# Will this change to a Trainium2 kernel pass its check?

The kernel runs 3 model parts in a row (loftr, citri, dsdec) on the 8 cores of one Trainium2 chip. It is written with Tile and Bass and kept as a source tree under src/, which a build step joins into one file. The check builds it, runs it in the instruction-level simulator with the race detector on, and compares the outputs with a reference. The source before the change passes.

## The change

~~~diff
--- a/src/citri/down.py
+++ b/src/citri/down.py
@@ -3,7 +3,7 @@
 from src.citri.plan import WDOWN
 from src.common import stream
 from src.common.gemm import block, product
-from src.common.ops import AF, OP, spread
+from src.common.ops import AF, OP
 W, BANK = 14, 5
 def begin(k, n):
     a = k.a
@@ -43,15 +43,6 @@
         nc.scalar.wait_ge(k.pe, n.pe + i + 1)
         nc.scalar.activation(out=a.psend[:, o, :], in_=out, func=AF.Identity, bias=a.vc2[:, at:at + 1]).then_inc(k.act, 1)
     return n._replace(pe=n.pe + len(blocks), act=n.act + len(blocks))
-def rest(k, n):
-    pool, a = k.nc.gpsimd, k.a
-    pool.wait_ge(k.dve, n.dve)
-    pool.wait_ge(k.pair.parts, HALF)
-    pool.tensor_tensor(a.yT[:], a.precv[:], spread(a.gl[:, 2, :], 2, 128), OP.mult).then_inc(k.pool, 1)
-    pool.wait_ge(k.pool, n.pool + 1)
-    z = a.yT[:].rearrange("p (h b) t -> p h b t", h=2)
-    pool.tensor_tensor(z, z, spread(a.y0o[:], 1, 2), OP.add).then_inc(k.pool, 1)
-    return n._replace(pool=n.pool + 2)
 def own(k, n, blocks):
     for o in blocks:
         ins = product(k, k.a.f32(6 + o // 4)[:, o % 4 * 128:o % 4 * 128 + 128], ((block(k.a.wdown, i, o), k.a.hid2[:, i, 0, 0:128]) for i in range(8)))
@@ -59,11 +50,20 @@
             ins.then_inc(k.pe, 1)
             n = n._replace(pe=n.pe + 1)
     return n
-def gated(k, n, pe, pool):
+def scaled(k, n, pe):
+    for o in range(8):
+        k.nc.scalar.wait_ge(k.pe, pe - 1 + o // 4)
+        k.nc.scalar.mul(k.a.yT[:, o, :], k.a.f32(6 + o // 4)[:, o % 4 * 128:o % 4 * 128 + 128], k.a.gl[:, 2, o:o + 1]).then_inc(k.act, 1)
+    return n._replace(act=n.act + 8)
+def gated(k, n, act):
     nc, a = k.nc, k.a
-    nc.vector.wait_ge(k.pool, pool)
+    nc.vector.wait_ge(k.pair.parts, HALF)
     for o in range(8):
-        nc.vector.wait_ge(k.pe, pe - 1 + o // 4)
-        nc.vector.scalar_tensor_tensor(a.y1T[:, o, :], a.f32(6 + o // 4)[:, o % 4 * 128:o % 4 * 128 + 128], a.gl[:, 2, o:o + 1], a.yT[:, o, :], OP.mult, OP.add).then_inc(k.dve, 1)
-    return n._replace(dve=n.dve + 8)
+        nc.vector.scalar_tensor_tensor(a.y1T[:, o, :], a.precv[:, o, :], a.gl[:, 2, o:o + 1], a.y0o[:, o % 4, :], OP.mult, OP.add).then_inc(k.dve, 1)
+    nc.vector.wait_ge(k.act, act)
+    for h in range(2):
+        s = slice(4 * h, 4 * h + 4)
+        nc.vector.wait_ge(k.dve, n.dve + 4 * h + 4)
+        nc.vector.tensor_tensor(a.y1T[:, s, :], a.y1T[:, s, :], a.yT[:, s, :], OP.add).then_inc(k.dve, 1)
+    return n._replace(dve=n.dve + 10)
 
--- a/src/citri/load.py
+++ b/src/citri/load.py
@@ -10,6 +10,7 @@
 def taps(k, n):
     k.nc.tensor.wait_ge(k.small.taps, 16)
     k.nc.tensor.wait_ge(k.act, n.act)
+    k.nc.tensor.wait_ge(k.dve, n.dve)
     return consts.turn(k, n, k.a.vr2, 88, 7, k.a.vc2[:, 0:88])
 def columns(k, n):
     k.nc.tensor.wait_ge(k.small.citri, 112)
--- a/src/citri/out.py
+++ b/src/citri/out.py
@@ -1,7 +1,7 @@
 def turn(k, n, dve, mark):
     nc, a = k.nc, k.a
     for b in range(8):
-        nc.tensor.wait_ge(k.dve, dve - 7 + b)
+        nc.tensor.wait_ge(k.dve, dve - 1 + b // 4)
         ins = nc.tensor.transpose(a.bf(6)[:, b * 128:b * 128 + 128], a.y1T[:, b, :], a.ident[:])
     ins.then_inc(k.pe, 1)
     nc.scalar.wait_ge(k.pe, n.pe + 1)
--- a/src/citri/plan.py
+++ b/src/citri/plan.py
@@ -1,8 +1,8 @@
-WUP, WDOWN, WSQ, WEX = 4, 6, 7, 8
+WUP, WDOWN, WSQ, WEX = 11, 13, 14, 15
 DENSE = (
-    "ones10 vc2 diag wup wdown wsq wex vr3 vc3 csb cs turn ub mu2 c2 c2q rs3 gb2 hid2 pat wq3 qs qpad whose "
+    "ones10 vc2 diag wup wdown wsq wex vr3 vc3 csb cs turn ub mu2 c2 c2q rs3 gb2 hid2 pat wq3 rot lat2 lat3 lat4 lat5 latT2 qs qpad whose "
 )
 PAIR = (
-    "ident brow pat y0o gb2 h3p psend vc2 wup wdown wsq ysb wgate wupg wuk wukT wkv lat0 lat1 lat2 lat3 lat4 lat5 rot latT0 latT1 "
+    "ident brow pat y0o gb2 h3p psend vc2 wdown wsq ysb wuk wukT wkv lat3 lat4 lat5 latT3 latT4 latT5 "
 )
 
--- a/src/common/arena.py
+++ b/src/common/arena.py
@@ -47,18 +47,18 @@
 ]
 W1 = [("wk", [128, 4, 512], BF), ("wv", [128, 4, 512], BF), ("wq", [128, 4, 512], BF), ("wo", [128, 4, 512], BF)]
 W1B = [("wdown", [128, 8, 1024], BF)]
+W1C = [("wupg", [128, 16, 384], BF)]
 W2 = [("wmup", [128, 4, 1024], BF), ("wmdown", [128, 8, 512], BF)]
 W2B = [("wgate", [128, 16, 384], BF), ("hidall", [128, 8, 144], BF), ("fall", [128, 8, 96], BF)]
 W3 = [("wup", [128, 8, 1024], BF)]
 W3B = [(f"wuv{b}", [128, 2048], BF) for b in range(4)]
-W4 = [("wupg", [128, 16, 384], BF)]
+W4 = [(f"latT{b}", [128, 4, 512], BF) for b in range(3)]
 DIAG = [("diag", [128, 8, 11, 128], BF)]
-DIAGB = [(f"latT{b}", [128, 4, 512], BF) for b in range(6)]
-OWN = [("wq3", [128, 16, 384], BF), ("wsq", [128, 8, 128], BF), ("wex", [128, 1024], BF), *((f"lat{b}", [128, 4, 512], BF) for b in range(6)),
+DIAGB = [("wq3", [128, 16, 384], BF), ("wo3", [128, 16, 256], BF)]
+DIAGC = [("wdown3", [128, 24, 256], BF)]
+OWN = [*((f"latT{b}", [128, 4, 512], BF) for b in range(3, 6)), ("wsq", [128, 8, 128], BF), ("wex", [128, 1024], BF), *((f"lat{b}", [128, 4, 512], BF) for b in range(6)),
        ("rot", [128, 6, 4, 64], BF),
        ("wkv", [128, 16, 72], BF), ("wuk", [128, 4, 2, 128], BF), ("wukT", [128, 2, 512], BF)]
-LATE = [("wdown3", [128, 24, 256], BF)]
-LATE2 = [("wo3", [128, 16, 256], BF)]
 def plan():
     spots, marks = {}, {}
     def put(mark, base, items, room=None):
@@ -75,15 +75,16 @@
     put("act3b", c, ACT3B, 12832)
     e = put("w1", d, W1)
     put("w1b", d, W1B, e - d)
+    put("w1c", d, W1C, e - d)
     f = put("w2", e, W2)
     put("w2b", e, W2B, f - e)
     h = put("w3", f, W3)
     put("w3b", f, W3B, h - f)
     f = put("w4", h, W4)
-    g = max(put("diag", f, DIAG), put("diagb", f, DIAGB))
+    g = put("diag", f, DIAG)
+    put("diagb", f, DIAGB, g - f)
+    put("diagc", f, DIAGC, 12288)
     put("own", g, OWN)
-    put("late", g, LATE, 12288)
-    put("late2", spots["rot"][0], LATE2, 9472)
     return spots, marks
 class Arena:
     def __init__(self, nc):
--- a/src/common/exchange.py
+++ b/src/common/exchange.py
@@ -1,7 +1,9 @@
 from src.common.cores import CHIP_ARMS, engines, target
 EVERY = [list(range(8))]
-def broadcast(tc, *moves):
+def broadcast(tc, *moves, before=None):
     with tc.collective(replica_groups=EVERY, shared_outs=[dst for dst, _, _ in moves], sems=len(moves)) as cc:
+        if before:
+            before()
         incs = [cc.remote_dma_broadcast_einops(dst, src, remote_sem=recv, **pattern) for (dst, src, pattern), recv in zip(moves, cc.sems)]
         for (dst, _, _), recv, inc in zip(moves, cc.sems, incs):
             cc.wait_inc(recv, inc, acquire=[dst])
--- a/src/dsdec/cache.py
+++ b/src/dsdec/cache.py
@@ -13,7 +13,7 @@
         for h in range(2):
             k.nc.tensor.wait_ge(*((k.dve, dve) if h else (k.act, act)))
             if h == 0:
-                stream.wait(k.nc.tensor, k, LAT + first + i)
+                stream.wait(k.nc.tensor, k, LAT[first + i])
             cols = [slice(128 * (2 * h + c), 128 * (2 * h + c) + 128) for c in range(2)]
             transposes.turn(k, pair[h], ((k.a.lat[first + i][:, j, cols[c]], c * 512 + j * 128) for c in range(2) for j in range(4))).then_inc(k.pe, 1)
     return n._replace(pe=n.pe + 2 * len(banks))
--- a/src/dsdec/load.py
+++ b/src/dsdec/load.py
@@ -4,18 +4,17 @@
     return tile[:, :, 0:352], k.ins["dsdec_w_" + name].rearrange("(b p) c -> p b c", p=128), ()
 def values(k, b):
     return k.a.wuv[b][:], k.ins["dsdec_w_uv"].rearrange("(b p) h e -> p b (h e)", p=128)[:, b], ()
-def second(k):
-    a, ins = k.a, k.ins
-    return [(a.wq3[:], ins["dsdec_w_q"].rearrange("(b p) c -> p b c", p=128), ()), (a.wuk[:], ins["dsdec_w_uk"].rearrange("(b p) h e -> p b h e", p=128), ()),
-            *(cache(k, b) for b in range(2))]
-def rest(k):
-    return [*(cache(k, b) for b in range(2, 6)), (k.a.rot[:], k.ins["dsdec_rot_past"].rearrange("b (p j) c -> p b j c", p=128), ())]
+def keys(k):
+    return k.a.wuk[:], k.ins["dsdec_w_uk"].rearrange("(b p) h e -> p b h e", p=128), ()
+def second(k, conv):
+    return [(k.a.wq3[:], k.ins["dsdec_w_q"].rearrange("(b p) c -> p b c", p=128), ((k.pe, conv),)),
+            (k.a.rot[:], k.ins["dsdec_rot_past"].rearrange("b (p j) c -> p b j c", p=128), ())]
 def latent(k):
     k.nc.sync.dma_start(out=k.a.wkv[:], in_=k.ins["dsdec_w_kv"].rearrange("(b p) c -> p b c", p=128)).then_inc(k.small.latent, 16)
 def third(k):
-    return [columns_of(k, k.a.wgate, "gate"), columns_of(k, k.a.wupg, "up")]
+    return [*(values(k, b) for b in range(4)), columns_of(k, k.a.wgate, "gate")]
 def fourth(k):
-    return [*(values(k, b) for b in range(4)), (k.a.wo3[:], k.ins["dsdec_w_o"].rearrange("(b p) c -> p b c", p=128), ())]
+    return [(k.a.wo3[:], k.ins["dsdec_w_o"].rearrange("(b p) c -> p b c", p=128), ()), columns_of(k, k.a.wupg, "up")]
 def sixth(k):
     w = k.ins["dsdec_w_down"].rearrange("(r i) c -> i r c", r=8)
     t = k.a.wdown3[:].rearrange("p (r o) c -> p r o c", o=3)
--- a/src/dsdec/plan.py
+++ b/src/dsdec/plan.py
@@ -1,11 +1,10 @@
-WQ, WUK, LAT, ROT, WGATE, WUP, WUV, WO, WDOWN = 9, 10, 11, 17, 18, 19, 20, 24, 25
+LAT, WUK, WQ, ROT, WUV, WGATE, WO, WUP, WDOWN = (1, 2, 3, 5, 6, 7), 8, 16, 17, 18, 22, 23, 24, 25
 GATE = (
-    "ident eps e2r sq sqb vc2 gl wex x3f x3 x3q xg vc3 r3 r3c ones10 wq3 wkv qn qr turn wukT rot rotT lat2 lat3 lat4 lat5 latT2 latT3 latT4 latT5 wgate wupg "
-    "wdown hid2 precv yT y0o y1T "
+    "ident eps e2r sq sqb vc2 gl wex x3f x3 x3q xg vc3 r3 r3c ones10 wq3 wkv qn qr turn wukT rot rotT wuv0 wuv1 wuv2 wuv3 wgate wdown hid2 precv yT y0o y1T "
 )
 ATTEND = (
     "ones5 ident eps qall qpad kvall latn lsq gc krt turn latT0 latT1 latT2 latT3 latT4 latT5 rotT newT P smx dg PT whose pn PTn lat0 lat1 lat2 lat3 lat4 lat5 ctxT wuv0 wuv1 wuv2 "
-    "wuv3 wo3 fall "
+    "wuv3 wo3 wupg fall "
 )
 PROJECT = (
     "ones5 wo3 mixall "
--- a/src/dsdec/query.py
+++ b/src/dsdec/query.py
@@ -57,7 +57,7 @@
     nc.vector.wait_ge(k.pe, n.pe + 2)
     nc.vector.tensor_copy(qs[0:64, 8:10], a.f32(0)[0:64, 0:96].rearrange("p (i s b) -> p i s b", i=2, s=8)).then_inc(mark, 1)
     return n._replace(pe=n.pe + 2)
-def scatter(k):
+def scatter(k, before):
     exchange.broadcast(k.tc, (k.a.kvall[:], k.a.kvs[:], dict(rearrange="R (S b) c -> S b R c")),
-                       (k.a.qall[:].rearrange("p r i b -> p r (i b)"), k.a.qs[:].rearrange("p s i b -> p (s i b)"), dict(rearrange="R p (S f) -> S p R f")))
+                       (k.a.qall[:].rearrange("p r i b -> p r (i b)"), k.a.qs[:].rearrange("p s i b -> p (s i b)"), dict(rearrange="R p (S f) -> S p R f")), before=before)
 
--- a/src/dsdec/vectors.py
+++ b/src/dsdec/vectors.py
@@ -35,8 +35,7 @@
         for i in range(3):
             k.nc.vector.memset(a.whose[32 * i:32 * i + 32, t, 3 * t + i:3 * t + i + 1], 1.0).then_inc(k.dve, 1)
     return n._replace(dve=n.dve + 7, pool=n.pool + 2)
-def pads(k, n):
-    for t in (k.a.wgate, k.a.wupg):
-        k.nc.gpsimd.memset(t[:, :, 352:384], 0.0).then_inc(k.pool, 1)
-    return n._replace(pool=n.pool + 2)
+def pad(k, n, w):
+    k.nc.gpsimd.memset(w[:, :, 352:384], 0.0).then_inc(k.pool, 1)
+    return n._replace(pool=n.pool + 1)
 
--- a/src/loftr/load.py
+++ b/src/loftr/load.py
@@ -1,6 +1,7 @@
 import concourse.bass as bass
 from src.citri import load as citri
 from src.common import consts, stream
+from src.dsdec import load as cache
 from src.dsdec import vectors as dsdec
 from src.loftr.plan import WQ
 def weights(k, *names):
@@ -28,7 +29,7 @@
     bias(sp, k.small.loftr, 3, "b_o")
     consts.rows(sp, k.small.loftr, a.vr1b, [ins["loftr_" + v] for v in ("g_m", "b_m", "b_mup", "b_mdown")])
     sp.wait_ge(k.small.values, 32)
-    stream.run(k, WQ, weights(k, "w_q", "w_o"))
+    stream.run(k, WQ, [*weights(k, "w_q"), *(cache.cache(k, b) for b in range(2))])
     citri.vectors(k)
     dsdec.vectors(k)
 def columns(k, n):
--- a/src/loftr/plan.py
+++ b/src/loftr/plan.py
@@ -1,7 +1,7 @@
-WQ, WO, WMUP, WMDOWN = range(4)
+WQ, WO, WMUP, WMDOWN = 0, 4, 9, 10
 STATE = (
-    "ident ones5 ones10 ones11 e0 eps edge x vr1 vr1b brow vc1 xh st1 mv1 rs1 hT neg ek kk vv qT sn sd wk wv wq wo vr2 vr2b vc2 gl vr3 "
-    "gc csb "
+    "ident ones5 ones10 ones11 e0 eps edge x vr1 vr1b brow vc1 xh st1 mv1 rs1 hT neg ek kk vv qT sn sd wk wv wq vr2 vr2b vc2 gl vr3 "
+    "gc csb lat0 lat1 latT0 latT1 "
 )
 DENSE = (
     "ident e0 eps edge sall sn sd qT neg mixT x brow wo x1b ones5 mu1 c1 c1q rs2 h2 gb1 vc1 wmup hid1 wmdown y0c y0o "
--- a/src/schedule.py
+++ b/src/schedule.py
@@ -28,23 +28,28 @@
         n = kv.activate(k, n, p.pe)
         n = kv.state(k, n, k.mark.state)
         n = query.project(k, n)
+        n = cache.latents(k, n, 0, ((2, 3, 0), (6, 7, 0)))
         n = load2.taps(k, n)
         n = load2.columns(k, n)
         n = load.columns(k, n)
         n = consts.means(k, n)
         n = state.blank(k, n)
-        consts.warm(k, 3, 24)
         close(k, n, "state")
     return n
 def second(k, n):
     a = k.a
-    with section(k, "dense", "0123", plan1.DENSE + plan2.DENSE, ("h3", 1, "h3 wuk lat0 lat1", "4567"), ("y0r", 3, "y0r")):
+    with section(k, "dense", "0123", plan1.DENSE + plan2.DENSE, ("h3", 1, "h3 wuk", "4567"), ("y0r", 3, "y0r")):
         stream.behind(k, 1)
         n = vectors.columns(k, n)
         n = mlp.bias(k, n)
         n = norm2.bias(k, n)
         n = conv.diagonals(k, n, range(8))
         n = down.begin(k, n)
+        stream.run(k, plan3.LAT[2], [load3.cache(k, 2)])
+        stream.run(k, plan1.WO, load.weights(k, "w_o"))
+        stream.run(k, plan3.LAT[3], [*(load3.cache(k, b) for b in range(3, 6)), load3.keys(k)])
+        n = cache.latents(k, n, 2, ((1, 6, 0),))
+        consts.warm(k, 5, 16)
         n = state.total(k, n)
         n = query.mix(k, n)
         n = o = oproj.run(k, n)
@@ -62,18 +67,17 @@
         k.nc.vector.wait_ge(k.dve, n.dve)
         k.nc.vector.nop().then_inc(k.mark.h3, 1)
         n = u = up.run(k, n, True)
-        stream.run(k, plan3.WQ, load3.second(k))
+        stream.run(k, plan3.WQ, load3.second(k, c))
         close(k, n, "dense")
     k.tc.no_sync_barrier()
     return n, [u.act - 3 + b for b in range(4)]
 def half(k, n, free):
-    with section(k, "pair", "0123", plan2.PAIR, ("gate", 3, "e2s hid2", "4567")):
+    with section(k, "pair", "0123", plan2.PAIR, ("gate", 3, "e2s hid2 wup wgate", "4567")):
         stream.behind(k, 2)
         load3.latent(k)
-        stream.run(k, plan3.LAT + 2, load3.rest(k))
-        n = vectors.pads(k, n)
+        n = vectors.pad(k, n, k.a.wgate)
         n = cache.keys(k, n, 4)
-        n = cache.latents(k, n, 0, ((6, 7, 0), (6, 7, 1)))
+        n = cache.latents(k, n, 3, ((6, 7, 0), (5, 4, 0), (6, 7, 1)))
         before = n.act
         n = up.run(k, n, False, free, down.rows(k, n, before))
         n = n._replace(pe=n.pe + 1)
@@ -88,32 +92,28 @@
     a = k.a
     with section(k, "gate", "01234567", plan3.GATE, ("kvs", 1, "kvs"), ("qs", 2, "qs"), ("y1r", 1, "y1r")):
         stream.behind(k, 3)
-        stream.run(k, plan3.WGATE, load3.third(k))
+        stream.run(k, plan3.WUV, load3.third(k))
         n = down.own(k, n, range(6))
         n = gate.excite(k, n)
-        pool = down.rest(k, n).pool
         n = w = down.own(k, n, range(6, 8))
         n = gate.forward(k, n)
         n = f = query3.norm(k, n)
-        n = q = query3.project(k, n, f, k.mark.kvs)
+        n = h = down.scaled(k, n, w.pe)
+        n = query3.project(k, n, f, k.mark.kvs)
         n = query3.absorb(k, n, k.mark.qs)
         k.nc.tensor.wait_ge(k.mark.qs, 2)
-        n = g = down.gated(k, n._replace(pool=pool), w.pe, pool)
-        n = r = cache.rotary(k, n, (1, 2, 3))
-        n = s = cache.latents(k, n, 2, ((4, 5, 0),))
-        spots = ((0, 1, 0, r.dve - 1), (2, 3, r.act, r.dve))
-        before = n.pe
-        n = cache.copied(k, cache.turned(k, n, 3, spots), 3, spots, before)
-        n = cache.latents(k, n, 5, ((4, 5, 0),))
+        n = g = down.gated(k, n, h.act)
+        n = cache.rotary(k, n, (1, 2, 3))
         n = out2.turn(k, n, g.dve, k.mark.y1r)
         close(k, n, "gate")
     return n
 def fourth(k, n):
     with section(k, "attend", "0123456", plan3.ATTEND, ("mixs", 1, "mixs")):
         stream.behind(k, 4)
-        stream.run(k, plan3.WUV, load3.fourth(k))
+        stream.run(k, plan3.WO, load3.fourth(k))
         n = p = scores.pack(k, n)
         n = final.blank(k, n)
+        n = vectors.pad(k, n, k.a.wupg)
         k.nc.tensor.wait_ge(k.act, p.act)
         k.nc.tensor.wait_ge(k.dve, p.dve)
         n = u = scores.past(k, n, 0, range(5))
@@ -153,8 +153,9 @@
     gate.gather(k)
     stream.release(k)
     pair.parts(k, n)
-    n = third(k, n)
-    query3.scatter(k)
+    got = []
+    query3.scatter(k, lambda: got.append(third(k, n)))
+    (n,) = got
     stream.release(k)
     with solo(k, "rows1", k.y1[:, :], a.y1r[:]):
         rows.send(k, out2.places(k, k.y1), k.far.y1, k.sent.y1)
~~~

## Review

Nothing has been printed beyond the change itself, which moves tiles in src/common/arena.py, reorders streamed weights and replaces down.rest by down.scaled. Which sections, weights and stream positions does src/schedule.py order in its first 80 lines before the change?

~~~text
$ cat -n src/schedule.py | sed -n '1,80p'
1	from src.citri import conv, down, gate, pair, up
2	from src.citri import load as load2
3	from src.citri import norm as norm2
4	from src.citri import out as out2
5	from src.citri import plan as plan2
6	from src.common import consts, rows, stream
7	from src.common.kernel import START
8	from src.common.sections import close, section, solo
9	from src.dsdec import cache, context, final, latent, scores, vectors, weights
10	from src.dsdec import down as down3
11	from src.dsdec import load as load3
12	from src.dsdec import mlp as mlp3
13	from src.dsdec import oproj as oproj3
14	from src.dsdec import plan as plan3
15	from src.dsdec import query as query3
16	from src.loftr import kv, load, mlp, norm, oproj, out, query, state
17	from src.loftr import plan as plan1
18	def first(k):
19	    with section(k, "state", "01234567", plan1.STATE, ("state", 4, "ssend")):
20	        load.start(k)
21	        n = consts.fixed(k, START)
22	        k.nc.tensor.wait_ge(k.dve, 1)
23	        consts.warm(k, 3, 60)
24	        n, ready = norm.run(k, n)
25	        n = p = kv.project(k, n, ready)
26	        consts.warm(k, 5, 12)
27	        n = kv.counts(k, n)
28	        n = kv.activate(k, n, p.pe)
29	        n = kv.state(k, n, k.mark.state)
30	        n = query.project(k, n)
31	        n = load2.taps(k, n)
32	        n = load2.columns(k, n)
33	        n = load.columns(k, n)
34	        n = consts.means(k, n)
35	        n = state.blank(k, n)
36	        consts.warm(k, 3, 24)
37	        close(k, n, "state")
38	    return n
39	def second(k, n):
40	    a = k.a
41	    with section(k, "dense", "0123", plan1.DENSE + plan2.DENSE, ("h3", 1, "h3 wuk lat0 lat1", "4567"), ("y0r", 3, "y0r")):
42	        stream.behind(k, 1)
43	        n = vectors.columns(k, n)
44	        n = mlp.bias(k, n)
45	        n = norm2.bias(k, n)
46	        n = conv.diagonals(k, n, range(8))
47	        n = down.begin(k, n)
48	        n = state.total(k, n)
49	        n = query.mix(k, n)
50	        n = o = oproj.run(k, n)
51	        n = mlp.norm(k, n)
52	        n = mlp.up(k, n)
53	        n = vectors.turn(k, n)
54	        n = mlp.down(k, n)
55	        stream.run(k, plan1.WMUP, load.weights(k, "w_mup", "w_mdown"))
56	        stream.run(k, plan2.WUP, load2.second(k, o.pe))
57	        n, ready = conv.edges(k, n)
58	        n = conv.run(k, n, ready, lambda n: out.copy(k, out.turn(k, n), n.pe + 1, k.mark.y0r))
59	        c = n.pe
60	        n = vectors.blank(k, n)
61	        n = norm2.run(k, n, c)
62	        k.nc.vector.wait_ge(k.dve, n.dve)
63	        k.nc.vector.nop().then_inc(k.mark.h3, 1)
64	        n = u = up.run(k, n, True)
65	        stream.run(k, plan3.WQ, load3.second(k))
66	        close(k, n, "dense")
67	    k.tc.no_sync_barrier()
68	    return n, [u.act - 3 + b for b in range(4)]
69	def half(k, n, free):
70	    with section(k, "pair", "0123", plan2.PAIR, ("gate", 3, "e2s hid2", "4567")):
71	        stream.behind(k, 2)
72	        load3.latent(k)
73	        stream.run(k, plan3.LAT + 2, load3.rest(k))
74	        n = vectors.pads(k, n)
75	        n = cache.keys(k, n, 4)
76	        n = cache.latents(k, n, 0, ((6, 7, 0), (6, 7, 1)))
77	        before = n.act
78	        n = up.run(k, n, False, free, down.rows(k, n, before))
79	        n = n._replace(pe=n.pe + 1)
80	        n = gate.sums(k, n, k.mark.gate)
~~~

What do the lines of src/common/stream.py look like?

~~~text
$ grep -rnE '.*' src/common/stream.py
1:from src.common.kernel import RING
2:def run(k, first, loads):
3:    sp = k.nc.sync
4:    for i, (out, src, credits) in enumerate(loads, first):
5:        if i >= RING:
6:            sp.wait_ge(k.ring[i % RING], 16 * (i // RING))
7:        for sem, value in credits:
8:            sp.wait_ge(sem, value)
9:        sp.dma_start(out=out, in_=src).then_inc(k.ring[i % RING], 16)
10:def landed(k, i):
11:    return k.ring[i % RING], 16 * (i // RING + 1)
12:def wait(engine, k, i):
13:    engine.wait_ge(*landed(k, i))
14:def release(k):
15:    k.tc.no_sync_barrier()
16:    k.nc.gpsimd.nop().then_inc(k.go, 1)
17:    k.tc.no_sync_barrier()
18:def behind(k, i):
19:    k.nc.sync.wait_ge(k.go, i)
~~~

src/common/stream.py line 19 makes the sync queue wait on go; src/schedule.py lines 42 and 71 call it in the dense and pair sections. How do the latent loads get turned in src/dsdec/cache.py, and which semaphores guard the PSUM banks and latT copies there?

~~~text
$ grep -rnE '.*' src/dsdec/cache.py
1:from src.common import stream
2:from src.dsdec.plan import LAT, ROT, WUK
3:from src.common import transposes
4:def keys(k, n, bank):
5:    nc, a = k.nc, k.a
6:    stream.wait(nc.tensor, k, WUK)
7:    transposes.turn(k, bank, ((a.wuk[:, c, h, :], h * 512 + c * 128) for h in range(2) for c in range(4))).then_inc(k.pe, 1)
8:    nc.vector.wait_ge(k.pe, n.pe + 1)
9:    nc.vector.tensor_copy(a.wukT[:].rearrange("p h c -> p (h c)"), a.bf(bank)).then_inc(k.dve, 1)
10:    return n._replace(pe=n.pe + 1, dve=n.dve + 1)
11:def turned(k, n, first, banks):
12:    for i, (*pair, act, dve) in enumerate(banks):
13:        for h in range(2):
14:            k.nc.tensor.wait_ge(*((k.dve, dve) if h else (k.act, act)))
15:            if h == 0:
16:                stream.wait(k.nc.tensor, k, LAT + first + i)
17:            cols = [slice(128 * (2 * h + c), 128 * (2 * h + c) + 128) for c in range(2)]
18:            transposes.turn(k, pair[h], ((k.a.lat[first + i][:, j, cols[c]], c * 512 + j * 128) for c in range(2) for j in range(4))).then_inc(k.pe, 1)
19:    return n._replace(pe=n.pe + 2 * len(banks))
20:def copied(k, n, first, banks, pe):
21:    nc = k.nc
22:    for i, (*pair, _, _) in enumerate(banks):
23:        for h, (engine, copy, sem) in enumerate(((nc.scalar, nc.scalar.copy, k.act), (nc.vector, nc.vector.tensor_copy, k.dve))):
24:            engine.wait_ge(k.pe, pe + 2 * i + h + 1)
25:            copy(k.a.latT[first + i][:, 2 * h:2 * h + 2, :].rearrange("p c s -> p (c s)"), k.a.bf(pair[h])).then_inc(sem, 1)
26:    return n._replace(act=n.act + len(banks), dve=n.dve + len(banks))
27:def latents(k, n, first, banks):
28:    banks = [(x, y, n.act + left, n.dve + left) for x, y, left in banks]
29:    return copied(k, turned(k, n, first, banks), first, banks, n.pe)
30:def rotary(k, n, banks):
31:    nc, a = k.nc, k.a
32:    stream.wait(nc.tensor, k, ROT)
33:    for i in range(3):
34:        bank = a.bf(banks[i])
35:        transposes.turn(k, banks[i], ((a.rot[:, 2 * i + b, j, :], b * 512 + j * 128) for b in range(2) for j in range(4))).then_inc(k.pe, 1)
36:        engine, copy, sem = ((nc.scalar, nc.scalar.copy, k.act) if i == 1 else (nc.vector, nc.vector.tensor_copy, k.dve))
37:        engine.wait_ge(k.pe, n.pe + i + 1)
38:        copy(a.rotT[:, 2 * i:2 * i + 2, :].rearrange("p b s -> p (b s)"), bank[0:64, :]).then_inc(sem, 1)
39:    return n._replace(pe=n.pe + 3, act=n.act + 1, dve=n.dve + 2)
~~~

src/dsdec/cache.py lines 14 and 16 wait on act, dve and the load for banks 2, 3, 6, 7 in the state section. Hazards to settle are those banks, bank 5 in the pair section, banks 1, 5, 6 in dense, overlaps of wupg, wuv, wq3, gl ordering in scaled and the nested collective. What reads which bank in kv.state, and by which semaphore?

~~~text
$ cat -n src/loftr/kv.py | sed -n '1,50p'
1	from src.common.ops import AF, OP
2	from src.loftr.config import TILES
3	from src.common.gemm import product
4	KEYS, VALUES = (2, 3), (6, 7)
5	def project(k, n, ready):
6	    nc, a = k.nc, k.a
7	    for i, (w, sem, banks) in enumerate(((a.wk, k.small.keys, KEYS), (a.wv, k.small.values, VALUES))):
8	        for t, (first, m) in enumerate(TILES):
9	            out = a.f32(banks[t])[:m, :]
10	            product(k, out, [(a.e0[:, 0:m], a.brow[:, i, :], (sem, 32))] +
11	                    [(a.hT[:, b, first:first + m], w[:, b, :], *[ready[t][b]] * (i == 0)) for b in range(4)]).then_inc(k.pe, 1)
12	    return n._replace(pe=n.pe + 4)
13	def counts(k, n):
14	    k.nc.vector.wait_ge(k.small.edge, 16)
15	    for t, (first, m) in enumerate(TILES):
16	        k.nc.vector.tensor_copy(k.a.vv[:m, t, :, 64:65], k.a.edge[:m, t:t + 1].unsqueeze(1).broadcast_to([m, 4, 1])).then_inc(k.dve, 1)
17	    return n._replace(dve=n.dve + 2)
18	def activate(k, n, pe):
19	    nc, a = k.nc, k.a
20	    keys = [a.f32(KEYS[t])[:m, :] for t, (_, m) in enumerate(TILES)]
21	    for t, (first, m) in enumerate(TILES):
22	        nc.vector.wait_ge(k.pe, pe - 3 + t)
23	        nc.vector.tensor_scalar(a.neg[:m, t, :], keys[t], 0.0, None, OP.min).then_inc(k.dve, 1)
24	        nc.scalar.wait_ge(k.dve, n.dve + t + 1)
25	        nc.scalar.activation(out=a.ek[:m, t, :], in_=a.neg[:m, t, :], func=AF.Exp).then_inc(k.act, 1)
26	    nc.scalar.wait_ge(k.small.edge, 16)
27	    for t, (first, m) in enumerate(TILES):
28	        nc.vector.wait_ge(k.act, n.act + t + 1)
29	        nc.vector.scalar_tensor_tensor(a.kk[:m, t, :], keys[t], 0.0, a.ek[:m, t, :], OP.max, OP.add).then_inc(k.dve, 1)
30	        v = a.f32(VALUES[t])[:m, :].rearrange("p (g c) -> p g c", g=4)
31	        mask = a.edge[:m, t:t + 1]
32	        nc.scalar.wait_ge(k.pe, pe - 1 + t)
33	        nc.scalar.activation(out=a.vv[:m, t, :, 0:64], in_=v[:, :, 0:64], func=AF.Copy, scale=mask).then_inc(k.act, 1)
34	        nc.scalar.activation(out=a.vv[:m, t, :, 65:129], in_=v[:, :, 64:128], func=AF.Copy, scale=mask).then_inc(k.act, 1)
35	    return n._replace(act=n.act + 6, dve=n.dve + 4)
36	def state(k, n, mark):
37	    nc, a = k.nc, k.a
38	    nc.tensor.wait_ge(k.dve, n.dve)
39	    nc.tensor.wait_ge(k.act, n.act)
40	    for h in range(2):
41	        for g in (2 * h, 2 * h + 1):
42	            out = a.f32(h)[:, (g % 2) * 129:(g % 2) * 129 + 129]
43	            ins = product(k, out, ((a.kk[:m, t, g * 128:g * 128 + 128], a.vv[:m, t, g, :]) for t, (_, m) in enumerate(TILES)))
44	        ins.then_inc(k.pe, 1)
45	        p = a.f32(h)[:, 0:258].rearrange("p (g c) -> p g c", g=2)
46	        nc.scalar.wait_ge(k.pe, n.pe + h + 1)
47	        nc.scalar.activation(out=a.ssend[0:64, 2 * h:2 * h + 2, :], in_=p[0:64, :, 0:65], func=AF.Copy).then_inc(mark, 1)
48	        nc.vector.wait_ge(k.pe, n.pe + h + 1)
49	        nc.vector.tensor_copy(a.ssend[64:128, 2 * h:2 * h + 2, :], p[64:128, :, 64:129]).then_inc(mark, 1)
50	    return n._replace(pe=n.pe + 2)
~~~

src/loftr/kv.py lines 38 and 39 make PE wait for both engines after the keys and values banks were read. Which banks do query.project and query.mix use, and with which waits?

~~~text
$ cat -n src/loftr/query.py | sed -n '1,44p'
1	from src.common import stream
2	from src.common.ops import AF, OP
3	from src.loftr.config import NP, SMALL
4	from src.loftr.plan import WQ
5	from src.common.gemm import block, product
6	def project(k, n):
7	    nc, a = k.nc, k.a
8	    stream.wait(nc.tensor, k, WQ)
9	    nc.tensor.wait_ge(k.small.loftr, 96)
10	    for h in range(2):
11	        for b in (2 * h, 2 * h + 1):
12	            out = a.f32(4 + h)[:, (b % 2) * NP:(b % 2) * NP + NP]
13	            ins = product(k, out, [(block(a.brow, 2, b), a.e0[:])] + [(block(a.wq, i, b), a.hT[:, i, :]) for i in range(4)])
14	        ins.then_inc(k.pe, 1)
15	    for h in range(2):
16	        nc.vector.wait_ge(k.pe, n.pe + h + 1)
17	        nc.vector.tensor_scalar(a.neg[:, h, 0:2 * NP], a.f32(4 + h)[:, 0:2 * NP], 0.0, None, OP.min).then_inc(k.dve, 1)
18	    for h in range(2):
19	        ek = a.ek[:, h, 0:2 * NP]
20	        nc.scalar.wait_ge(k.dve, n.dve + h + 1)
21	        nc.scalar.activation(out=ek, in_=a.neg[:, h, 0:2 * NP], func=AF.Exp).then_inc(k.act, 1)
22	        nc.vector.wait_ge(k.act, n.act + h + 1)
23	        out = a.qT[:, 2 * h:2 * h + 2, :].rearrange("p b c -> p (b c)")
24	        nc.vector.scalar_tensor_tensor(out, a.f32(4 + h)[:, 0:2 * NP], 0.0, ek, OP.max, OP.add).then_inc(k.dve, 1)
25	    return n._replace(pe=n.pe + 2, act=n.act + 2, dve=n.dve + 4)
26	def mix(k, n):
27	    nc, a = k.nc, k.a
28	    for h in range(2):
29	        for i, (w, bank) in enumerate(((a.sd, 3), (a.sn, 1))):
30	            if h == 0:
31	                nc.tensor.wait_ge(k.act, n.act - 1 + i)
32	                nc.tensor.wait_ge(k.dve, n.dve - 1 + i)
33	            for g in (2 * h, 2 * h + 1):
34	                ins = nc.tensor.matmul(a.f32(bank + h)[:, (g % 2) * NP:(g % 2) * NP + NP], w[:, g, :], a.qT[:, g, :], start=True, stop=True)
35	            ins.then_inc(k.pe, 1)
36	        den = a.neg[:, h, 0:2 * NP]
37	        nc.scalar.wait_ge(k.pe, n.pe + 2 * h + 1)
38	        nc.scalar.activation(out=den, in_=a.f32(3 + h)[:, 0:2 * NP], func=AF.Ln, scale=SMALL, bias=a.eps[:, 2:3]).then_inc(k.act, 1)
39	        nc.scalar.wait_ge(k.act, n.act + 2 * h + 1)
40	        nc.scalar.activation(out=den, in_=den, func=AF.Exp, scale=-1.0, bias=a.eps[:, 3:4]).then_inc(k.act, 1)
41	        nc.vector.wait_ge(k.pe, n.pe + 2 * h + 2)
42	        nc.vector.wait_ge(k.act, n.act + 2 * h + 2)
43	        nc.vector.tensor_tensor(a.mixT[:, 2 * h:2 * h + 2, :].rearrange("p b c -> p (b c)"), a.f32(1 + h)[:, 0:2 * NP], den, OP.mult).then_inc(k.dve, 1)
44	    return n._replace(pe=n.pe + 4, act=n.act + 4, dve=n.dve + 2)
~~~

src/loftr/query.py lines 31 and 32 make PE wait for act and dve in mix, which comes after the dense turn on banks 1 and 6. src/schedule.py line 78 shows up.run in the pair section taking free and down.rows. Which banks does src/citri/up.py write in each mode, and which waits guard bank 5 after the new latents in the pair section?

~~~text
$ grep -rnE '.*' src/citri/up.py
1:from src.citri.config import ORDER, SUM, VEC
2:from src.citri.pair import HALF
3:from src.citri.plan import WUP
4:from src.common import stream
5:from src.common.gemm import block, product
6:from src.common.ops import AF, OP
7:def run(k, n, own, free=(), between=None):
8:    nc, a = k.nc, k.a
9:    x, j, width = (a.h3, 0, 129) if own else (a.h3p, 1, 128)
10:    if not own:
11:        nc.tensor.wait_ge(k.pair.h3, HALF)
12:    for o in range(8):
13:        out = a.f32(o % 4)
14:        if o >= 4 or not own:
15:            nc.tensor.wait_ge(k.act, n.act + o - 3 if o >= 4 else free[o])
16:        ready = [[(k.dve, n.dve - 7 + i), stream.landed(k, WUP + b // 4)] if own and o == 0 else [] for i, b in enumerate(ORDER)]
17:        product(k, out[:, 0:width], ((block(a.wup, b, o), x[:, i, 0:width], *ready[i]) for i, b in enumerate(ORDER))).then_inc(k.pe, 1)
18:        if own:
19:            at = VEC["b_up"] + o
20:            nc.vector.wait_ge(k.pe, n.pe + o + 1)
21:            nc.vector.tensor_tensor(a.gb2[:, o:o + 1], out[:, 128:129], a.vc2[:, at:at + 1], OP.add).then_inc(k.dve, 1)
22:            nc.scalar.wait_ge(k.dve, n.dve + o + 1)
23:        nc.scalar.wait_ge(k.pe, n.pe + o + 1)
24:        with nc.allow_low_precision(reason="sums of 128 positions as operands of PE"):
25:            nc.scalar.activation(out=a.hid2[:, o, j, 0:128], in_=out[:, 0:128], func=AF.Gelu_apprx_tanh, bias=a.gb2[:, o:o + 1],
26:                                 accum_out=a.hid2[:, o, j, SUM:SUM + 1]).then_inc(k.act, 1)
27:        if between:
28:            between(o)
29:    return n._replace(pe=n.pe + 8, act=n.act + 8, dve=n.dve + (8 if own else 0))
~~~

The change replaces down.rest and rewrites down.gated. What do begin, rows, partial and own in src/citri/down.py wait for before the change?

~~~text
$ cat -n src/citri/down.py | sed -n '1,68p'
1	from src.citri.config import NEXT, SUM, VEC
2	from src.citri.pair import HALF
3	from src.citri.plan import WDOWN
4	from src.common import stream
5	from src.common.gemm import block, product
6	from src.common.ops import AF, OP, spread
7	W, BANK = 14, 5
8	def begin(k, n):
9	    a = k.a
10	    k.nc.gpsimd.memset(a.pat[:, 0:6], 1.0).then_inc(k.pool, 1)
11	    k.nc.gpsimd.memset(a.pat[:, 6:7], 128.0).then_inc(k.pool, 1)
12	    k.nc.gpsimd.memset(a.pat[:, 7:14], 0.0).then_inc(k.pool, 1)
13	    k.nc.sync.dma_start(out=a.brow[0:1, 0:2, :].rearrange("o i c -> o (i c)"), in_=k.ins["citri_b_down0"].rearrange("(o c) -> o c", o=1)).then_inc(k.small.bdown, 16)
14	    return n._replace(pool=n.pool + 3)
15	def rows(k, n, act):
16	    nc, a = k.nc, k.a
17	    out = [a.f32(BANK)[:, o * W:o * W + W] for o in range(8)]
18	    def piece(i):
19	        nc.tensor.wait_ge(k.act, act + i + 1)
20	        for o in range(8):
21	            ins = nc.tensor.matmul(out[o], block(a.wdown, i, o), a.hid2[:, i, :, NEXT.start:SUM + 1:2], start=False, stop=i == 7, skip_group_check=True)
22	        return ins
23	    def between(o):
24	        if o == 0:
25	            stream.wait(nc.tensor, k, WDOWN)
26	            nc.tensor.wait_ge(k.small.bdown, 16)
27	            for i in range(8):
28	                nc.tensor.matmul(out[i], a.brow[:, i // 4, i % 4 * 128:i % 4 * 128 + 128], a.pat[:], start=i == 0, stop=False, skip_group_check=True)
29	        elif o > 1:
30	            piece(o - 2)
31	        if o == 7:
32	            piece(6)
33	            piece(7).then_inc(k.pe, 1)
34	    return between
35	def partial(k, n, blocks, act):
36	    nc, a = k.nc, k.a
37	    for i, o in enumerate(blocks):
38	        out = a.f32(o % 4)[:, 0:128]
39	        if o >= 4:
40	            nc.tensor.wait_ge(k.act, act + o - 3)
41	        product(k, out, ((block(a.wdown, i, o), a.hid2[:, i, 1, 0:128]) for i in range(8))).then_inc(k.pe, 1)
42	        at = VEC["b_down"] + o
43	        nc.scalar.wait_ge(k.pe, n.pe + i + 1)
44	        nc.scalar.activation(out=a.psend[:, o, :], in_=out, func=AF.Identity, bias=a.vc2[:, at:at + 1]).then_inc(k.act, 1)
45	    return n._replace(pe=n.pe + len(blocks), act=n.act + len(blocks))
46	def rest(k, n):
47	    pool, a = k.nc.gpsimd, k.a
48	    pool.wait_ge(k.dve, n.dve)
49	    pool.wait_ge(k.pair.parts, HALF)
50	    pool.tensor_tensor(a.yT[:], a.precv[:], spread(a.gl[:, 2, :], 2, 128), OP.mult).then_inc(k.pool, 1)
51	    pool.wait_ge(k.pool, n.pool + 1)
52	    z = a.yT[:].rearrange("p (h b) t -> p h b t", h=2)
53	    pool.tensor_tensor(z, z, spread(a.y0o[:], 1, 2), OP.add).then_inc(k.pool, 1)
54	    return n._replace(pool=n.pool + 2)
55	def own(k, n, blocks):
56	    for o in blocks:
57	        ins = product(k, k.a.f32(6 + o // 4)[:, o % 4 * 128:o % 4 * 128 + 128], ((block(k.a.wdown, i, o), k.a.hid2[:, i, 0, 0:128]) for i in range(8)))
58	        if o % 4 == 3:
59	            ins.then_inc(k.pe, 1)
60	            n = n._replace(pe=n.pe + 1)
61	    return n
62	def gated(k, n, pe, pool):
63	    nc, a = k.nc, k.a
64	    nc.vector.wait_ge(k.pool, pool)
65	    for o in range(8):
66	        nc.vector.wait_ge(k.pe, pe - 1 + o // 4)
67	        nc.vector.scalar_tensor_tensor(a.y1T[:, o, :], a.f32(6 + o // 4)[:, o % 4 * 128:o % 4 * 128 + 128], a.gl[:, 2, o:o + 1], a.yT[:, o, :], OP.mult, OP.add).then_inc(k.dve, 1)
68	    return n._replace(dve=n.dve + 8)
~~~

src/citri/down.py lines 24 to 28 write bank 5 after WDOWN and bdown waits, while cache.py line 24 lets the scalar engine read bank 5 for the second pair-section turn; PE waits for the first copy alone. The change makes the scalar engine read gl in scaled after waiting on pe alone. Which engine writes gl in src/citri/gate.py, and does the scalar queue wait for it before scaled?

~~~text
$ cat -n src/citri/gate.py | sed -n '1,61p'
1	from src.citri.config import NEXT, VEC
2	from src.citri.down import BANK, W
3	from src.citri.plan import WEX, WSQ
4	from src.common import exchange, stream
5	from src.common.ops import AF, AX, OP, spread
6	from src.common.gemm import product
7	ROWS, X, SQ = slice(0, 96), slice(96, 120), 120
8	def sums(k, n, mark):
9	    nc, a = k.nc, k.a
10	    y = a.f32(BANK)[:, 0:8 * W].rearrange("p (b j c) -> p b j c", b=8, j=2)
11	    nc.gpsimd.wait_ge(k.pool, n.pool)
12	    nc.gpsimd.tensor_copy(a.e2s[:, X].rearrange("p (b c) -> p b c", b=4), a.y0o[:, :, NEXT]).then_inc(mark, 1)
13	    nc.vector.wait_ge(k.pe, n.pe)
14	    with nc.allow_low_precision(reason="sums of all positions as operands of PE"):
15	        nc.vector.tensor_reduce(a.ysb[:], y[:, :, :, 6], AX.X, OP.add).then_inc(k.dve, 1)
16	    nc.vector.tensor_copy(a.e2s[:, ROWS].rearrange("p (b j c) -> p b j c", b=8, j=2), y[:, :, :, 0:6]).then_inc(mark, 1)
17	    return n._replace(dve=n.dve + 1)
18	def squeeze(k, n, mark):
19	    nc, a = k.nc, k.a
20	    stream.wait(nc.tensor, k, WSQ)
21	    nc.tensor.wait_ge(k.dve, n.dve)
22	    out = a.f32(4)[:, 0:1]
23	    product(k, out, ((a.wsq[:, i, :], a.ysb[:, i:i + 1]) for i in range(8))).then_inc(k.pe, 1)
24	    nc.vector.wait_ge(k.pe, n.pe + 1)
25	    nc.vector.tensor_copy(a.e2s[:, SQ:SQ + 1], out).then_inc(mark, 1)
26	    return n._replace(pe=n.pe + 1)
27	def gather(k):
28	    exchange.broadcast(k.tc, (k.a.e2r[:], k.a.e2s[:], exchange.GATHER))
29	def excite(k, n):
30	    nc, a = k.nc, k.a
31	    nc.vector.tensor_reduce(a.sq[:, 0:1], a.e2r[:, :, SQ], AX.X, OP.add).then_inc(k.dve, 1)
32	    nc.scalar.wait_ge(k.dve, n.dve + 1)
33	    nc.scalar.activation(out=a.sqb[:], in_=a.sq[:, 0:1], func=AF.Relu, scale=1 / 1024, bias=a.vc2[:, VEC["b_sq"]:VEC["b_sq"] + 1]).then_inc(k.act, 1)
34	    parts = a.e2r[:, :, ROWS].rearrange("p (q h) (b j c) -> p h j b q c", h=2, b=8, j=2)
35	    for h in range(2):
36	        out = a.x3f[:].rearrange("p b (q h c) -> p h b q c", q=4, h=2)[:, h]
37	        nc.vector.tensor_tensor(out, parts[:, h, 0], parts[:, 1 - h, 1], OP.add).then_inc(k.dve, 1)
38	    stream.wait(nc.tensor, k, WEX)
39	    nc.tensor.wait_ge(k.act, n.act + 1)
40	    for o in range(8):
41	        ins = nc.tensor.matmul(a.f32(4)[:, o:o + 1], a.wex[:, o * 128:o * 128 + 128], a.sqb[:], start=True, stop=True)
42	    ins.then_inc(k.pe, 1)
43	    nc.vector.wait_ge(k.pe, n.pe + 1)
44	    nc.vector.tensor_tensor(a.gl[:, 1, :], a.f32(4)[:, 0:8], a.vc2[:, VEC["b_ex"]:VEC["b_ex"] + 8], OP.add).then_inc(k.dve, 1)
45	    nc.scalar.wait_ge(k.dve, n.dve + 4)
46	    nc.scalar.activation(out=a.gl[:, 1, :], in_=a.gl[:, 1, :], func=AF.Tanh, scale=0.5).then_inc(k.act, 1)
47	    nc.scalar.preload_act_table_set("natural_log_exp_and_others")
48	    nc.vector.wait_ge(k.act, n.act + 2)
49	    nc.vector.scalar_tensor_tensor(a.gl[:, 2, :], a.gl[:, 1, :], 1.0, a.gl[:, 0, :], OP.add, OP.mult).then_inc(k.dve, 1)
50	    return n._replace(pe=n.pe + 1, act=n.act + 2, dve=n.dve + 5)
51	def forward(k, n):
52	    nc, a = k.nc, k.a
53	    x = a.e2r[:, :, X].rearrange("p r (b c) -> p b r c", b=4)
54	    t = a.x3f[:].rearrange("p b (r c) -> p b r c", r=8)
55	    out = a.x3[:].rearrange("p b (r c) -> p b r c", r=8)
56	    nc.vector.wait_ge(k.dve, n.dve)
57	    nc.vector.tensor_tensor(a.x3f[:], a.x3f[:], spread(a.gl[:, 2, :], 2, 48), OP.mult).then_inc(k.dve, 1)
58	    nc.vector.wait_ge(k.dve, n.dve + 1)
59	    for h in range(2):
60	        nc.vector.tensor_tensor(out[:, 4 * h:4 * h + 4], t[:, 4 * h:4 * h + 4], x, OP.add).then_inc(k.dve, 1)
61	    return n._replace(dve=n.dve + 3)
~~~

The change puts scaled between query3.norm and query3.project and puts third inside scatter. Which counts do norm, project and absorb in src/dsdec/query.py use, and which banks and engines?

~~~text
$ cat -n src/dsdec/query.py | sed -n '1,62p'
1	from src.common import exchange, stream
2	from src.common.ops import AF, OP, spread
3	from src.dsdec.config import VEC
4	from src.dsdec.plan import WQ
5	from src.common.gemm import product
6	def norm(k, n):
7	    nc, a = k.nc, k.a
8	    nc.scalar.wait_ge(k.dve, n.dve)
9	    nc.scalar.activation(out=a.x3q[:], in_=a.x3[:], func=AF.Square).then_inc(k.act, 1)
10	    nc.vector.wait_ge(k.dve, n.dve)
11	    for i in range(2):
12	        g = a.vc3[:, VEC["g_a"] + 8 * i:VEC["g_a"] + 8 * i + 8]
13	        nc.vector.tensor_tensor(a.xg[:, 8 * i:8 * i + 8, :], a.x3[:], spread(g, 2, 48), OP.mult).then_inc(k.dve, 1)
14	    nc.tensor.wait_ge(k.act, n.act + 1)
15	    product(k, a.f32(5)[:, 0:48], ((a.ones10[:], a.x3q[:, b, :]) for b in range(8))).then_inc(k.pe, 1)
16	    product(k, a.f32(0)[0:48, 0:1], ((a.x3q[:, b, :], a.ones10[:, 0:1]) for b in range(8))).then_inc(k.pe, 1)
17	    for i, (out, src, m) in enumerate(((a.r3[:], a.f32(5)[:, 0:48], 128), (a.r3c[:], a.f32(0)[0:48, 0:1], 48))):
18	        nc.scalar.wait_ge(k.pe, n.pe + i + 1)
19	        nc.scalar.activation(out=out, in_=src, func=AF.Ln, bias=a.eps[:m, 1:2]).then_inc(k.act, 1)
20	        nc.scalar.wait_ge(k.act, n.act + 2 * i + 2)
21	        nc.scalar.activation(out=out, in_=out, func=AF.Exp, scale=-0.5).then_inc(k.act, 1)
22	    return n._replace(pe=n.pe + 2, act=n.act + 5, dve=n.dve + 2)
23	def project(k, n, factor, mark):
24	    nc, a = k.nc, k.a
25	    q, r, kv = a.f32(1)[:, 0:96], a.f32(2)[0:64, 0:96], a.f32(3)[0:48, 0:72]
26	    stream.wait(nc.tensor, k, WQ)
27	    for out, at, m in ((q, 0, 128), (r, 128, 64)):
28	        for h in range(2):
29	            c = slice(h * 192 + at, h * 192 + at + m)
30	            ready = [[(k.dve, factor.dve - 1 + i // 8)] if i % 8 == 0 else [] for i in range(16)]
31	            ins = product(k, out[:, h * 48:h * 48 + 48], ((a.wq3[:, i, c], a.xg[:, i, :], *ready[i]) for i in range(16)))
32	        ins.then_inc(k.pe, 1)
33	    nc.tensor.wait_ge(k.small.latent, 16)
34	    product(k, kv, ((a.xg[:, i, :], a.wkv[:, i, :]) for i in range(16))).then_inc(k.pe, 1)
35	    nc.vector.wait_ge(k.act, factor.act - 2)
36	    for i, (out, src, m) in enumerate(((a.qn, q, 128), (a.qr, r, 64))):
37	        nc.vector.wait_ge(k.pe, n.pe + i + 1)
38	        nc.vector.tensor_tensor(out[:], src.rearrange("p (h t) -> p h t", h=2), spread(a.r3[0:m, :], 1, 2), OP.mult).then_inc(k.dve, 1)
39	    nc.scalar.wait_ge(k.act, factor.act)
40	    nc.scalar.wait_ge(k.pe, n.pe + 3)
41	    nc.scalar.activation(out=a.kvs[:], in_=kv, func=AF.Copy, scale=a.r3c[:, 0:1]).then_inc(mark, 1)
42	    return n._replace(pe=n.pe + 3, dve=n.dve + 2)
43	def absorb(k, n, mark):
44	    nc, a = k.nc, k.a
45	    nc.tensor.wait_ge(k.act, n.act)
46	    nc.tensor.wait_ge(k.dve, n.dve - 1)
47	    for c in range(4):
48	        for h in range(2):
49	            at = (2 * c + h) * 48
50	            ins = nc.tensor.matmul(a.f32(5)[:, at:at + 48], a.wukT[:, h, c * 128:c * 128 + 128], a.qn[:, h, :], start=True, stop=True)
51	    ins.then_inc(k.pe, 1)
52	    nc.tensor.wait_ge(k.dve, n.dve)
53	    nc.tensor.matmul(a.f32(0)[0:64, 0:96], a.turn[:], a.qr[:].rearrange("p h t -> p (h t)"), start=True, stop=True).then_inc(k.pe, 1)
54	    nc.scalar.wait_ge(k.pe, n.pe + 1)
55	    qs = a.qs[:].rearrange("p s i b -> p i s b")
56	    nc.scalar.copy(qs[:, 0:8], a.f32(5)[:, 0:384].rearrange("p (i s b) -> p i s b", i=8, s=8)).then_inc(mark, 1)
57	    nc.vector.wait_ge(k.pe, n.pe + 2)
58	    nc.vector.tensor_copy(qs[0:64, 8:10], a.f32(0)[0:64, 0:96].rearrange("p (i s b) -> p i s b", i=2, s=8)).then_inc(mark, 1)
59	    return n._replace(pe=n.pe + 2)
60	def scatter(k):
61	    exchange.broadcast(k.tc, (k.a.kvall[:], k.a.kvs[:], dict(rearrange="R (S b) c -> S b R c")),
62	                       (k.a.qall[:].rearrange("p r i b -> p r (i b)"), k.a.qs[:].rearrange("p s i b -> p (s i b)"), dict(rearrange="R p (S f) -> S p R f")))
~~~

src/citri/up.py line 11 makes PE wait on pair.h3 before the products of the pair section. Which engine and section send h3 and parts in src/citri/pair.py, and does any wait there order the scalar copy of bank 5?

~~~text
$ grep -rnE '.*' src/citri/pair.py
1:from src.common import exchange
2:from src.common.sections import solo
3:HALF = 16
4:def norm(k):
5:    with solo(k, "pair", k.a.h3[:], k.a.h3p[:]):
6:        exchange.to_partner(k, ((k.mark.h3, 1),), k.a.h3p[:], k.a.h3[:], k.pair.h3, k.pair.credit)
7:        k.nc.gpsimd.nop().then_inc(k.mark.pair, 1)
8:    k.tc.no_sync_barrier()
9:def parts(k, n):
10:    with solo(k, "parts", k.a.psend[:], k.a.precv[:]):
11:        exchange.to_partner(k, ((k.pair.credit, HALF), (k.act, n.act)), k.a.precv[:], k.a.psend[:], k.pair.parts)
12:        k.nc.gpsimd.nop().then_inc(k.mark.parts, 1)
13:    k.tc.no_sync_barrier()
~~~

src/citri/pair.py line 6 waits on mark.h3 in the Pool engine, and no line there makes PE wait for a scalar read of bank 5. src/common/gemm.py decides where the waits of product land. Do product and block in src/common/gemm.py wait on anything beyond the operands given, such as a bank's earlier reader?

~~~text
$ cat -n src/common/gemm.py | sed -n '1,9p'
1	def product(k, out, pieces, start=True, stop=True, shared=False):
2	    pieces = list(pieces)
3	    for i, (w, x, *waits) in enumerate(pieces):
4	        for sem, value in waits:
5	            k.nc.tensor.wait_ge(sem, value)
6	        ins = k.nc.tensor.matmul(out, w, x, start=start and i == 0, stop=stop and i == len(pieces) - 1, skip_group_check=shared)
7	    return ins
8	def block(w, i, o, size=128):
9	    return w[:, i, o * size:o * size + size]
~~~

Which bank do the turns in src/common/transposes.py write, and does that helper wait for anything itself?

~~~text
$ grep -rnE '.*' src/common/transposes.py
1:def turn(k, bank, pieces):
2:    for src, at in pieces:
3:        n, m = src.shape
4:        ins = k.nc.tensor.transpose(k.a.bf(bank)[0:m, at:at + n], src, k.a.ident[0:n, 0:n])
5:    return ins
~~~

src/common/transposes.py shows a turn that waits for nothing itself, and src/common/gemm.py waits on given pieces. The lines read do not show whether the detector judges by order or by time. They leave bank 5 in the pair section without a wait between the scalar copy of latT4 and the PE writes of down.rows; Tile's handling of a critical inside the collective also stays open. What does the check report for the changed kernel?

## Verdict

1. The change turns lat3, lat4 and lat5 in the pair section on banks (6,7), (5,4), (6,7); before, both turns there used 6 and 7.
2. cache.py lines 23-25: the scalar engine copies bank 5 as the second copy, reaching act n.act+2. The third turn waits for act and dve plus 1 (left 1), thus for the first copies.
3. up.py line 15 then waits for free[0], a dense-section count lower than n.act; line 11 waits for pair.h3. down.py lines 24-28 write bank 5 at o 0 after WDOWN and bdown. The first wait past the copy is piece(0), down.py line 19, at o 2. The PE write is unordered with the scalar read: it should fire.
4. Bank 4 is closed by left 0 against dve after keys.
5. State banks 2, 3, 6, 7: kv.py lines 38-39, plus the new dve wait in taps. Dense banks 1 and 6: query.py lines 31-32.
6. gl: query.py line 8 makes the scalar engine wait for dve after excite and forward. out.turn waits for dve after the sums, which wait for scaled.
7. wq3 over diag waits for pe c; wupg, wuv and wo3 rest on Tile's section lists, whose handling was not read. They are likely closed.
8. A critical inside the collective: the scheduler's handling was not read and stays open. Step 3 weighs most.

Forecast: data race.

## The check

~~~text
tile_stack_loftr_citri_dsdec.py: 49 modules, 1617 lines
E   concourse.bass_interp.WorkerRaceCondition: Worker process crashed during simulation: 1 (exit code 1), 3 (exit code 1), 4 (exit code 1), 7 (exit code 1)
E   Worker 1 raised bass_rust.PsumBankConflict: PSUM bank conflict (core 0): PE WRITE(bank5) and the earlier Activation READ(bank5) both use PSUM bank 5, partitions 0-31, and nothing orders them: the earlier instruction is Activation instruction #75 and engine PE is only synchronized with Activation instructions through #74. Two engines may not access one 2048-byte PSUM bank within the same 32-partition quadrant at the same time, reads included and whether or not their bytes overlap (here partitions 0-127 on Activation and 0-127 on PE): the bank is one single-ported RAM per partition and the hardware does not arbitrate. On trn2 the NEFF runs to completion and NRT reports TRAINIUM_NC_ERROR_TYPE_PSUM_COLLISION (NRT_EXEC_COMPLETED_WITH_ERR, code 1004), a colliding read can return corrupted data and a colliding Activation or DVE write is mostly dropped; measured for every pairing of a PE write, an Activation read or write and a DVE read or write in one block, clean across quadrants and across banks. Order the two with a semaphore wait, or put them on different banks. (neuron-cc's schedul
E   Prior Instruction I-2576 : ACT TensorCopy wait:S[at_pe]>=58 out=[dt.bfloat16@timed_kernel/latT4_230_set:[[2048, 128], [1, 1024]]] in=[dt.bfloat16@bank5_set:[[1024, 128], [1, 1024]]]  update:S[at_act]++1 layer=timed_kernel
E   Current Instruction I-2597 :  PE Matmult wait:S[small_bdown]>=16 out=[dt.float32@bank5_set:[[512, 128], [1, 14]]] in=[dt.bfloat16@timed_kernel/pat_181_set:[[14, 128], [1, 14]], dt.bfloat16@timed_kernel/brow_101_set:[[2048, 128], [1, 128]]] start_tensor_calc=True stop_tensor_calc=False tile_size=(128, 128) tile_position=(0, 0)  layer=timed_kernel
E   Prior READ AP: PhysicalAccessPattern(ap=[[1024, 128], [1, 1024]], offset=0, dtype=dt.bfloat16, dynamic_ap_info=None, memref='bank5', memsetref='bank5_set', shape_register=None, bass_ap=None)
E   Current WRITE AP: PhysicalAccessPattern(ap=[[512, 128], [1, 14]], offset=0, dtype=dt.float32, dynamic_ap_info=None, memref='bank5', memsetref='bank5_set', shape_register=None, bass_ap=None)
E   Prior Instruction Traceback:
E     File "test_sim_stack_loftr_citri_dsdec.py", line 1161, in test_tile_stack_loftr_citri_dsdec
E       _rtest()
E     File "test_sim_stack_loftr_citri_dsdec.py", line 867, in test_tile_stack_loftr_citri_dsdec
E       _ret = tile_stack_loftr_citri_dsdec_kernel(tc, ins, outs)
E     File "src/main.py:9, in tile_stack_loftr_citri_dsdec_kernel
E       schedule__run(common_kernel__Kernel(tc, ins, outs))
E     File "src/schedule.py:152, in schedule__run
E       n = schedule__half(k, n, free)
E     File "src/schedule.py:80, in schedule__half
E       n = dsdec_cache__latents(k, n, 3, ((6, 7, 0), (5, 4, 0), (6, 7, 1)))
E     File "src/dsdec/cache.py:29, in dsdec_cache__latents
E       return dsdec_cache__copied(k, dsdec_cache__turned(k, n, first, banks), first, banks, n.pe)
E     File "src/dsdec/cache.py:25, in dsdec_cache__copied
E       copy(k.a.latT[first + i][:, 2 * h:2 * h + 2, :].rearrange("p c s -> p (c s)"), k.a.bf(pair[h])).then_inc(sem, 1)
E   Current Instruction Traceback:
E     File "test_sim_stack_loftr_citri_dsdec.py", line 1161, in test_tile_stack_loftr_citri_dsdec
E       _rtest()
E     File "test_sim_stack_loftr_citri_dsdec.py", line 867, in test_tile_stack_loftr_citri_dsdec
E       _ret = tile_stack_loftr_citri_dsdec_kernel(tc, ins, outs)
E     File "src/main.py:9, in tile_stack_loftr_citri_dsdec_kernel
E       schedule__run(common_kernel__Kernel(tc, ins, outs))
E     File "src/schedule.py:152, in schedule__run
E       n = schedule__half(k, n, free)
E     File "src/schedule.py:82, in schedule__half
E       n = citri_up__run(k, n, False, free, citri_down__rows(k, n, before))
E     File "src/citri/up.py:28, in citri_up__run
E       between(o)
E     File "src/citri/down.py:28, in between
E       nc.tensor.matmul(out[i], a.brow[:, i // 4, i % 4 * 128:i % 4 * 128 + 128], a.pat[:], start=i == 0, stop=False, skip_group_check=True)
E   (The other workers' errors are in this exception's `raised`, and on stderr.)
1 failed
~~~

## Finding the cause

The check answered with a PSUM bank conflict on bank 5: the scalar copy of latT4 is Activation instruction 75 and PE is synchronized through 74 when down.py line 28 writes. Which pair of instructions do the messages in check.log name?

~~~text
$ grep -rnE 'PsumBankConflict|RaceCondition|SemaphoreRace|Prior Instruction I|Current Instruction I' check.log
254:E   concourse.bass_interp.WorkerRaceCondition: Worker process crashed during simulation: 1 (exit code 1), 3 (exit code 1), 4 (exit code 1), 7 (exit code 1)
255:E   Worker 1 raised bass_rust.PsumBankConflict: PSUM bank conflict (core 0): PE WRITE(bank5) and the earlier Activation READ(bank5) both use PSUM bank 5, partitions 0-31, and nothing orders them: the earlier instruction is Activation instruction #75 and engine PE is only synchronized with Activation instructions th
257:E   Prior Instruction I-2576 : ACT TensorCopy wait:S[at_pe]>=58 out=[dt.bfloat16@timed_kernel/latT4_230_set:[[2048, 128], [1, 1024]]] in=[dt.bfloat16@bank5_set:[[1024, 128], [1, 1024]]]  update:S[at_act]++1 layer=timed_kernel
258:E   Current Instruction I-2597 :  PE Matmult wait:S[small_bdown]>=16 out=[dt.float32@bank5_set:[[512, 128], [1, 14]]] in=[dt.bfloat16@timed_kernel/pat_181_set:[[14, 128], [1, 14]], dt.bfloat16@timed_kernel/brow_101_set:[[2048, 128], [1, 128]]] start_tensor_calc=True stop_tensor_calc=False tile_size=(128, 128) tile_
~~~

The message puts the late write at src/citri/down.py line 28 inside between. Which waits stand ahead of that matmul in the changed file?

~~~text
$ cat -n src/citri/down.py | sed -n '15,34p'
15	def rows(k, n, act):
16	    nc, a = k.nc, k.a
17	    out = [a.f32(BANK)[:, o * W:o * W + W] for o in range(8)]
18	    def piece(i):
19	        nc.tensor.wait_ge(k.act, act + i + 1)
20	        for o in range(8):
21	            ins = nc.tensor.matmul(out[o], block(a.wdown, i, o), a.hid2[:, i, :, NEXT.start:SUM + 1:2], start=False, stop=i == 7, skip_group_check=True)
22	        return ins
23	    def between(o):
24	        if o == 0:
25	            stream.wait(nc.tensor, k, WDOWN)
26	            nc.tensor.wait_ge(k.small.bdown, 16)
27	            for i in range(8):
28	                nc.tensor.matmul(out[i], a.brow[:, i // 4, i % 4 * 128:i % 4 * 128 + 128], a.pat[:], start=i == 0, stop=False, skip_group_check=True)
29	        elif o > 1:
30	            piece(o - 2)
31	        if o == 7:
32	            piece(6)
33	            piece(7).then_inc(k.pe, 1)
34	    return between
~~~

The traceback names src/schedule.py lines 80 and 82 in half. Where is before taken in the changed half, so that its value can be compared with the three scalar copies of latents?

~~~text
$ cat -n src/schedule.py | sed -n '73,92p'
73	    return n, [u.act - 3 + b for b in range(4)]
74	def half(k, n, free):
75	    with section(k, "pair", "0123", plan2.PAIR, ("gate", 3, "e2s hid2 wup wgate", "4567")):
76	        stream.behind(k, 2)
77	        load3.latent(k)
78	        n = vectors.pad(k, n, k.a.wgate)
79	        n = cache.keys(k, n, 4)
80	        n = cache.latents(k, n, 3, ((6, 7, 0), (5, 4, 0), (6, 7, 1)))
81	        before = n.act
82	        n = up.run(k, n, False, free, down.rows(k, n, before))
83	        n = n._replace(pe=n.pe + 1)
84	        n = gate.sums(k, n, k.mark.gate)
85	        m, act = n, n.act
86	        n = down.partial(k, n, range(1), act)
87	        n = gate.squeeze(k, n, k.mark.gate)
88	        n = down.partial(k, n, range(1, 8), act)
89	        close(k, n, "pair")
90	    return n
91	def third(k, n):
92	    a = k.a
~~~

The one message printed, that of worker 1 (core 0), names the instructions I-2576 and I-2597, and src/schedule.py line 81 takes before after latents, so the second of three scalar copies is count before minus 1. Does the check pass once down.rows waits for that count ahead of its first write to bank 5?

The message names a PE write of bank 5 (I-2597, src/citri/down.py line 28) after a scalar read of bank 5 (I-2576, src/dsdec/cache.py line 25) and says that nothing orders them. src/schedule.py line 80, set by the change, turns lat4 on banks 5 and 4, so the scalar engine copies bank 5 as the second of three copies. The third turn has left 1 and makes PE wait for the first copy. After it, src/citri/up.py line 15 waits for free[0], an older count, and down.between(0) waits for WDOWN and bdown. piece(0), the first wait past the copy, comes at o 2. In half, before is taken after latents, so bank 5's copy is act count before minus 1.

~~~diff
--- a/src/citri/down.py
+++ b/src/citri/down.py
@@ -24,6 +24,7 @@
         if o == 0:
             stream.wait(nc.tensor, k, WDOWN)
             nc.tensor.wait_ge(k.small.bdown, 16)
+            nc.tensor.wait_ge(k.act, act - 1)
             for i in range(8):
                 nc.tensor.matmul(out[i], a.brow[:, i // 4, i % 4 * 128:i % 4 * 128 + 128], a.pat[:], start=i == 0, stop=False, skip_group_check=True)
         elif o > 1:
~~~

The check should pass: PE starts the rows in bank 5 after the scalar copy of latT4, and the scalar engine needs nothing from that PE write to make the copy, so no cycle arises. A second fault behind the first, such as one in the nested gate section, is unlikely.

~~~text
tile_stack_loftr_citri_dsdec.py: 49 modules, 1618 lines
Relative error of output 0 in the simulator: 2.717e-03
Relative error of output 1 in the simulator: 4.004e-03
Relative error of output 2 in the simulator: 4.575e-03
1 passed
~~~

## Why

The change makes src/schedule.py turn lat4 in the pair section on banks 5 and 4, so the scalar engine copies bank 5 into latT4 as the second of its three copies (src/dsdec/cache.py line 25). The third turn makes PE wait only for the first copies. PE then writes bank 5 at src/citri/down.py line 28 after waits that do not cover the second copy. The run reported a PsumBankConflict: the read was Activation instruction 75, and PE was synchronized through 74. One added wait for k.act at act - 1 ahead of that write made the check pass. Here the first rows write to bank 5 failed while unordered with a latents copy from that bank, and held when PE waited for that copy or no pair-section latents copy read bank 5.

Read before the verdict: src/schedule.py:1-80, src/loftr/kv.py:1-50, src/loftr/query.py:1-44, src/citri/down.py:1-68, src/citri/gate.py:1-61, src/dsdec/query.py:1-62, src/common/gemm.py:1-9.
